# Will this change to a Trainium2 kernel pass its check?

The kernel runs 3 model parts in a row (unet, mamba780, pythia1b) on the 8 cores of one Trainium2 chip. It is written with Tile and Bass and kept as a source tree under src/, which a build step joins into one file. The check builds it, runs it in the instruction-level simulator with the race detector on, and compares the outputs with a reference. The source before the change passes.

## The change

~~~diff
--- a/src/schedule.py
+++ b/src/schedule.py
@@ -1,3 +1,4 @@
+from concourse import mybir
 from src.common import arena, stream
 from src.common.exchange import GAIN, PIECES, arrival, on_rank0_wait, sends_done
 from src.common.kernel import BF
@@ -143,7 +144,7 @@
 def pythia_layer(k):
     b = k.ps
     k.sp.wait_ge(k.sem("mo.xp"), 1)
-    k.sp.wait_ge(k.sem("mg.r24"), 64)
+    k.sp.wait_ge(k.sem("mg.l"), 16 * 5)
     stream.issue(k, pythia.L_PO, pythia.out(k) + pythia.down(k, 1))
     m_output.sum24(k, b[6])
     rows.partial_send(k, 0)
@@ -218,8 +219,9 @@
         pythia_layer(k)
         last_rows(k, y1)
         k.sp.wait_ge(*stream.loaded(k, pythia.L_DN1))
-    store(k, k.outs[0], y0)
-    for j, i in enumerate(rows.BLOCKS):
-        store(k, k.outs[1][128 * i : 128 * i + 128], y1[j])
-    k.nc.sync.dma_start(out=k.outs[2], in_=k.sb["y2row"][:])
+    with k.tc.manual_schedule(engines={mybir.EngineType.SP}):
+        store(k, k.outs[0], y0)
+        for j, i in enumerate(rows.BLOCKS):
+            store(k, k.outs[1][128 * i : 128 * i + 128], y1[j])
+        k.nc.sync.dma_start(out=k.outs[2], in_=k.sb["y2row"][:])
 
~~~

## Review

The diff changes a wait in pythia_layer from mg.r24 at 64 to mg.l at 80 and puts the final stores under a manual schedule on SP. What stands around both hunks in src/schedule.py?

~~~text
$ cat -n src/schedule.py | sed -n '140,219p'
140	    load_table(k, SQRT)
141	    rows.partial_pe(k, 4, b[3], (k.sem("mg.out"), 3))
142	    rows.copy(k, 4, b[3])
143	def pythia_layer(k):
144	    b = k.ps
145	    k.sp.wait_ge(k.sem("mo.xp"), 1)
146	    k.sp.wait_ge(k.sem("mg.r24"), 64)
147	    stream.issue(k, pythia.L_PO, pythia.out(k) + pythia.down(k, 1))
148	    m_output.sum24(k, b[6])
149	    rows.partial_send(k, 0)
150	    rows.partial_pe(k, 5, b[1], (k.sem("mg.t"), 3))
151	    rows.copy(k, 5, b[1])
152	    rows.partial_send(k, 1)
153	    p_norm.mean(k, b[6][:, 312:336])
154	    rows.partial_pe(k, 6, b[2], (k.sem("mg.t"), 4))
155	    rows.copy(k, 6, b[2])
156	    rows.squares_scale(k)
157	    p_norm.variance(k, b[6][:, 336:360])
158	    load_table(k, EXP)
159	    rows.partial_pe(k, 7, b[7], rows.copied(k, 0))
160	    rows.partial_pe(k, 8, b[5], rows.copied(k, 1))
161	    p_norm.affine(k, 0, "ha")
162	    p_norm.affine(k, 1, "hm")
163	    p_output.begin(k)
164	    k.pe.wait_ge(*rows.copied(k, 2))
165	    for i, out in enumerate((b[4][:, 0:48], b[4][:, 48:96], b[6][:, 0:48])):
166	        p_qkv.project(k, i, out)
167	    rows.copy(k, 7, b[7])
168	    rows.copy(k, 8, b[5])
169	    rows.partial_send(k, 2)
170	    k.pe.wait_ge(*rows.copied(k, 3))
171	    p_qkv.finish(k, b[4][:, 0:96], b[6][:, 0:48], b[0])
172	    k.pe.wait_ge(*rows.copied(k, 5))
173	    p_attention.scores(k, b[3], b[1])
174	    p_attention.softmax(k, b[1])
175	    ffn.up(k, b[0], range(0, 4))
176	    k.pe.wait_ge(k.sem("pq.dv"), 3)
177	    p_attention.turn(k, b[3], b[4])
178	    p_attention.mix(k, b[6])
179	    ffn.up(k, b[0], range(4, 8))
180	    load_table(k, GELU)
181	    ffn.gelu(k, b[0])
182	    p_output.partial(k, b[1])
183	    p_output.send(k, b[1])
184	    on_rank0_wait(k, "un.rows", GAIN, "y0.ok")
185	def last_rows(k, y1):
186	    b = k.ps
187	    rows.finish(k, 0, b[2], rows.copied(k, 8))
188	    rows.send(k, y1[0], 0)
189	    rows.finish(k, 1, b[5])
190	    rows.send(k, y1[1], 1)
191	    rows.finish(k, 2, b[7])
192	    p_output.reduce_dve(k)
193	    rows.send(k, y1[2], 2)
194	    p_output.rows(k, b[0])
195	    for j in range(3):
196	        k.pool.wait_ge(k.sem(f"mo.own{j}"), 48)
197	        on_rank0_wait(k, f"mo.rows{j}", GAIN, f"y1.{j}")
198	    k.pool.wait_ge(k.sem("po.y"), 16)
199	    k.pool.wait_ge(k.sem("agl"), PIECES * 5)
200	    k.pool.wait_ge(k.sem("mg.l"), 16 * 10)
201	    k.pool.wait_ge(k.sem("mr.l"), 16 * 3)
202	    sends_done(k, 4)
203	def store(k, out, dram):
204	    with k.tc.If(k.rank(k.sp) == 0):
205	        k.nc.sync.dma_start(out=out, in_=dram[:, :])
206	def run(k):
207	    arena.place(k, unet.PLAN)
208	    arena.place(k, mamba.PLAN)
209	    arena.place(k, pythia.PLAN)
210	    arena.banks(k)
211	    y0 = k.nc.dram_tensor("y0_rows", [512, 1280], BF)
212	    y1 = [k.nc.dram_tensor(f"y1_rows{j}", [128, 1536], BF) for j in range(3)]
213	    with arena.section(k, "unet"):
214	        unet_layer(k)
215	    with arena.section(k, "mamba", [("y0.ok", [y0]), *((f"y1.{j}", [y1[j]]) for j in range(3))]):
216	        mamba_stream(k, y0)
217	        mamba_layer(k, y0)
218	        pythia_layer(k)
219	        last_rows(k, y1)
~~~

Lines 143-147 place the changed wait on SP just before the issue of L_PO, and line 200 waits on mg.l for 160 on Pool; those lines did not show how the stores are ordered. Which lines of src/ increment or wait on the semaphores mg.l and mg.r24 named in the diff, and which use mo.xp?

~~~text
$ grep -rnE 'mg\.|mo\.xp|L_PO\b|manual_schedule' src
src/mamba/output.py:12:    turn(k, [(dst, s["yT"][:, ch, 384 - LAST : 384]) for ch, dst in enumerate(rows)]).then_inc(k.sem("mo.xp"), 1)
src/mamba/output.py:14:    a.wait_ge(k.sem("mo.xp"), 1)
src/mamba/output.py:24:    turn(k, zip(columns(turned, 12, LAST), columns(x[:], 12))).then_inc(k.sem("mo.xp"), 1)
src/mamba/output.py:25:    a.wait_ge(k.sem("mo.xp"), 2)
src/mamba/output.py:30:    pe.wait_ge(k.sem("mg.t"), 1)
src/mamba/output.py:38:    here, sent = k.sem("mg.r24"), k.sem("mg.l")
src/mamba/output.py:39:    p.wait_ge(k.sem("mg.sq"), 1)
src/mamba/output.py:47:    pe.wait_ge(k.sem("mg.r24"), 64)
src/mamba/output.py:53:    v.wait_ge(k.sem("mg.r24"), 64)
src/mamba/rows.py:10:    deal(k, s["rx"][:, :, 0:1280], s["xt"][:, 0:3], "R (S a) i c -> S a i (R c)", k.sem("mr.x"), k.sem("mg.l"))
src/mamba/rows.py:26:    k.pool.wait_ge(k.sem("mg.sq"), 3)
src/mamba/rows.py:28:        deal(k, k.sb["ssr"][32 * n : 32 * n + ROWS], k.sb["ssq"][:], "R (S a) i -> S a R i", k.sem("mr.s"), k.sem("mg.l"))
src/mamba/rows.py:41:    for wait in ((k.sem("mg.t"), 2 + x // 3), *waits):
src/mamba/rows.py:53:    k.pool.wait_ge(k.sem("mg.r24"), 64)
src/mamba/gate.py:7:    k.act.activation(k.sb["sz"][:, c], bank[:, 0:MINE], ACT.Identity, scale=k.sb["rst"][:, c : c + 1]).then_inc(k.sem("mg.z"), 1)
src/mamba/gate.py:9:    k.act.wait_ge(k.sem("mg.z"), 3 - c)
src/mamba/gate.py:10:    k.act.activation(k.sb["sz"][:, c], k.sb["sz"][:, c], ACT.Silu).then_inc(k.sem("mg.ac"), 1)
src/mamba/gate.py:14:    v.wait_ge(k.sem("mg.ac"), 3 - c)
src/mamba/gate.py:18:        v.tensor_tensor(s["ysum"][:, c - 1], y, s["ysum"][:, c - 1], ALU.add).then_inc(k.sem("mg.dv"), 1)
src/mamba/gate.py:19:        v.wait_ge(k.sem("mg.dv"), 3 - c)
src/mamba/gate.py:21:    v.tensor_tensor(s["mg"][:, c], y, s["sz"][:, c], ALU.mult).then_inc(k.sem("mg.out"), 1)
src/mamba/gate.py:22:    a.wait_ge(k.sem("mg.out"), 3 - c)
src/mamba/gate.py:24:        a.wait_ge(k.sem("mg.sq"), 2 - c)
src/mamba/gate.py:25:    a.activation(s["sqj"][:], s["mg"][:, c], ACT.Square, accum_out=s["ssq"][:, c : c + 1]).then_inc(k.sem("mg.sq"), 1)
src/mamba/gate.py:29:    pe.wait_ge(k.sem("mg.out"), n)
src/mamba/gate.py:30:    turn_blocks(k, zip(columns(b, 3), columns(s["mg"][:, c], 3))).then_inc(k.sem("mg.pe"), 1)
src/mamba/gate.py:31:    v.wait_ge(k.sem("mg.pe"), n)
src/mamba/gate.py:35:        v.tensor_tensor(s["gT24"][:, :, 0:24], src[:, :, 104:128], gain.to_broadcast([128, 3, 24]), ALU.mult).then_inc(k.sem("mg.t"), 1)
src/mamba/gate.py:36:    v.tensor_tensor(s["gT"][:, :, 128 * c : 128 * c + 128], src, gain.to_broadcast([128, 3, 128]), ALU.mult).then_inc(k.sem("mg.t"), 1)
src/pythia/output.py:6:from src.pythia.plan import L_DN0, L_DN1, L_PO
src/pythia/output.py:16:    pe.wait_ge(ring(k, L_PO), TURN * (L_PO // RING + 1))
src/pythia/output.py:34:    deal(k, s["rv"][:], s["po"][:].rearrange("p c t -> p (c t)"), "R p (S f) -> S p R f", k.sem("po.r"), k.sem("mg.l"))
src/pythia/output.py:49:    to_all(k, s["y2row"][:], s["y2s"][:], "R p c -> S p (R c)", k.sem("po.y"), k.sem("mg.l"))
src/pythia/plan.py:20:L_VP, L_UP0, L_UP1, L_DN0, L_PO, L_DN1 = range(MAMBA_LOADS, MAMBA_LOADS + 6)
src/schedule.py:98:    proj.gate(k, b[6], 1, "mg.z", 1)
src/schedule.py:103:    proj.gate(k, b[6], 0, "mg.z", 2)
src/schedule.py:122:    k.pe.wait_ge(k.sem("mg.t"), 2)
src/schedule.py:127:    rows.partial_pe(k, 1, b[5], (k.sem("mg.dv"), 2))
src/schedule.py:141:    rows.partial_pe(k, 4, b[3], (k.sem("mg.out"), 3))
src/schedule.py:145:    k.sp.wait_ge(k.sem("mo.xp"), 1)
(45 lines in all)
~~~

The grep answered: mg.l is passed at src/mamba/output.py:38, src/mamba/rows.py:10 and 28, and src/pythia/output.py:34 and 49; mg.r24 is waited on elsewhere at 64. How many increments of mg.l does the exchange at line 38 of src/mamba/output.py produce?

~~~text
$ cat -n src/mamba/output.py | sed -n '1,70p'
1	from src.common.exchange import to_all
2	from src.common.kernel import ALU, AXIS, BF
3	from src.common.roots import by_act
4	from src.common.stream import RING, TURN, ring
5	from src.common.turn import columns, turn
6	from src.mamba.config import EPS, INNER, LAST
7	from src.mamba.plan import L_O
8	def residual_rows(k, bank_a, bank_b):
9	    s, a = k.sb, k.act
10	    wide, fold, x = bank_a[:].bitcast(BF), bank_b[:].bitcast(BF), s["xrow"]
11	    rows = columns(wide[0:LAST], 8) + columns(fold[0:LAST], 2)
12	    turn(k, [(dst, s["yT"][:, ch, 384 - LAST : 384]) for ch, dst in enumerate(rows)]).then_inc(k.sem("mo.xp"), 1)
13	    by = x[:, 0:1280].rearrange("p (r q) -> p r q", q=160)
14	    a.wait_ge(k.sem("mo.xp"), 1)
15	    a.copy(by[:, :, 0:128], wide[0:LAST, 0:1024].rearrange("p (r q) -> p r q", q=128))
16	    for h in range(2):
17	        a.copy(by[:, :, 128 + h : 160 : 2], fold[0:LAST, 128 * h : 128 * h + 128].rearrange("p (r c) -> p r c", r=8)).then_inc(k.sem("mo.x"), 1)
18	    a.wait_ge(k.sem("mo.x"), 2)
19	    a.copy(x[:, 1280:1536], x[:, 0:256]).then_inc(k.sem("mo.x"), 1)
20	def residual_turn(k, bank):
21	    s, pe, a, x = k.sb, k.pe, k.act, k.sb["xrow"]
22	    turned = bank[:].bitcast(BF)[:, 0 : 12 * LAST]
23	    pe.wait_ge(k.sem("mo.x"), 3)
24	    turn(k, zip(columns(turned, 12, LAST), columns(x[:], 12))).then_inc(k.sem("mo.xp"), 1)
25	    a.wait_ge(k.sem("mo.xp"), 2)
26	    a.copy(s["xres"][:].rearrange("p c t -> p (c t)"), turned).then_inc(k.sem("mo.x"), 1)
27	def partial24(k, bank):
28	    s, pe, a, p = k.sb, k.pe, k.act, k.pool
29	    pe.wait_ge(ring(k, L_O), TURN * (L_O // RING + 1))
30	    pe.wait_ge(k.sem("mg.t"), 1)
31	    for m in range(3):
32	        for n in range(3):
33	            mm = pe.matmul(bank[32 * n : 32 * n + 32, :], s["gT24"][:, m], s["wor"][:, m, 512 * n : 512 * n + 512], start=(m == 0), stop=(m == 2),
34	                           tile_position=(0, 32 * n))
35	    mm.then_inc(k.sem("mo.pe24"), 1)
36	    a.wait_ge(k.sem("mo.pe24"), 1)
37	    a.copy(s["p24"][:], bank[0:96, :]).then_inc(k.sem("mo.p24"), 1)
38	    here, sent = k.sem("mg.r24"), k.sem("mg.l")
39	    p.wait_ge(k.sem("mg.sq"), 1)
40	    to_all(k, s["ssg24"][:].unsqueeze(2), s["ssq"][128 - LAST : 128, 2:3], "R p i -> S p R i", here, sent)
41	    p.wait_ge(k.sem("mo.p24"), 1)
42	    for n in range(3):
43	        to_all(k, s["r24"][:, :, 512 * n : 512 * n + 512], s["p24"][32 * n : 32 * n + LAST, :], "R (h a) c -> S (R a) h c", here, sent, h=2)
44	def sum24(k, bank):
45	    s, pe, v, dv = k.sb, k.pe, k.dve, k.sem("mo.dv24")
46	    bank_s = bank[:, 12 * LAST : 13 * LAST]
47	    pe.wait_ge(k.sem("mg.r24"), 64)
48	    for ch in range(12):
49	        for h in range(2):
50	            mm = pe.matmul(bank[:, LAST * ch : LAST * ch + LAST], s["r24"][:, h, 128 * ch : 128 * ch + 128], s["pick"][0:96, 32 + 24 * h : 56 + 24 * h],
51	                           start=(h == 0), stop=(h == 1))
52	    mm.then_inc(k.sem("mo.pe24"), 1)
53	    v.wait_ge(k.sem("mg.r24"), 64)
54	    v.tensor_reduce(s["rs24"][:], s["ssg24"][:], AXIS.X, ALU.add).then_inc(dv, 1)
55	    v.wait_ge(dv, 1)
56	    v.tensor_scalar(s["dgs"][:], s["eye"][0:LAST, 0:LAST], s["rs24"][:], None, ALU.mult).then_inc(dv, 1)
57	    pe.wait_ge(dv, 2)
58	    pe.matmul(bank_s, s["ones_f"][0:LAST, :], s["dgs"][:]).then_inc(k.sem("mo.pe24"), 1)
59	    v.wait_ge(k.sem("mo.pe24"), 3)
60	    v.tensor_scalar(s["rsb"][:], bank_s, 1.0 / INNER, EPS, ALU.mult, ALU.add).then_inc(dv, 1)
61	    by_act(k, s["rsb"][:], dv, 3, k.sem("mo.rs"), 1)
62	    v.wait_ge(dv, 4)
63	    y = bank[:, 0 : 12 * LAST].rearrange("p (c t) -> p c t", t=LAST)
64	    v.tensor_tensor(s["xf"][:], y, s["rsb"][:].unsqueeze(1).to_broadcast([128, 12, LAST]), ALU.mult).then_inc(dv, 1)
65	    v.wait_ge(dv, 5)
66	    v.wait_ge(k.sem("mo.x"), 4)
67	    v.tensor_tensor(s["xT"][:, 0:12], s["xf"][:], s["xres"][:], ALU.add).then_inc(dv, 1)
~~~

The grep pointed to src/mamba/rows.py:10 and 28 as two more users of mg.l. How many dealt exchanges come from them, on which engine, and what do they wait for?

~~~text
$ cat -n src/mamba/rows.py | sed -n '1,80p'
1	from src.common.exchange import deal, to_rank0
2	from src.common.kernel import ALU, AXIS
3	from src.common.roots import by_pool
4	from src.mamba.config import CH, EPS, INNER, ROWS
5	BLOCKS = (2, 1, 0)
6	WHO = "ddadaaaaa"
7	def residual(k):
8	    s, p = k.sb, k.pool
9	    p.wait_ge(k.sem("un.y"), 4)
10	    deal(k, s["rx"][:, :, 0:1280], s["xt"][:, 0:3], "R (S a) i c -> S a i (R c)", k.sem("mr.x"), k.sem("mg.l"))
11	def repeat(k):
12	    k.pool.wait_ge(k.sem("mr.x"), 16)
13	    k.pool.tensor_copy(k.sb["rx"][:, :, 1280:CH], k.sb["rx"][:, :, 0:256]).then_inc(k.sem("mr.dup"), 1)
14	def spread(k, j, bank, *waits):
15	    s, i = k.sb, BLOCKS[j]
16	    for wait in ((k.sem("mr.dup"), 1), *waits):
17	        k.pe.wait_ge(*wait)
18	    for n in range(3):
19	        mm = k.pe.matmul(bank[32 * n : 32 * n + 32, :], s["eye_bf"][0:ROWS, 0:32], s["rx"][:, i, 512 * n : 512 * n + 512], tile_position=(0, 32 * n))
20	    mm.then_inc(k.sem("mr.sp"), 1)
21	    k.act.wait_ge(k.sem("mr.sp"), j + 1)
22	    k.act.copy(s["rxs"][:, i], bank[0:96, :]).then_inc(k.sem("mr.rx"), 1)
23	def squares_begin(k):
24	    k.pool.memset(k.sb["ssr"][:], 1.0)
25	def squares_send(k):
26	    k.pool.wait_ge(k.sem("mg.sq"), 3)
27	    for n in range(3):
28	        deal(k, k.sb["ssr"][32 * n : 32 * n + ROWS], k.sb["ssq"][:], "R (S a) i -> S a R i", k.sem("mr.s"), k.sem("mg.l"))
29	def squares_scale(k):
30	    v, dv, rs = k.dve, k.sem("mr.dv"), k.sb["rs"][:]
31	    v.wait_ge(k.sem("mr.s"), 48)
32	    v.tensor_reduce(rs, k.sb["ssr"][:].rearrange("p r i -> p i r"), AXIS.X, ALU.add).then_inc(dv, 1)
33	    v.wait_ge(dv, 1)
34	    v.tensor_scalar(rs, rs, 1.0 / INNER, EPS, ALU.mult, ALU.add).then_inc(dv, 1)
35	    k.pool.wait_ge(dv, 2)
36	    by_pool(k, rs).then_inc(k.sem("mr.pool"), 1)
37	def copied(k, x):
38	    return k.sem(f"mr.e{WHO[x]}"), WHO[: x + 1].count(WHO[x])
39	def partial_pe(k, x, bank, *waits):
40	    s, pe, i, n = k.sb, k.pe, BLOCKS[x // 3], x % 3
41	    for wait in ((k.sem("mg.t"), 2 + x // 3), *waits):
42	        pe.wait_ge(*wait)
43	    for m in range(3):
44	        mm = pe.matmul(bank[:], s["gT"][:, m, 128 * i : 128 * i + 128], s["wor"][:, m, 512 * n : 512 * n + 512], start=(m == 0), stop=(m == 2))
45	    mm.then_inc(k.sem("mr.pe"), 1)
46	def copy(k, x, bank):
47	    j, n = x // 3, x % 3
48	    eng = {"a": k.act, "d": k.dve}[WHO[x]]
49	    dst = (k.sb["pb"][:, j] if j < 2 else k.sb["pb2"][:])[:, 512 * n : 512 * n + 512]
50	    eng.wait_ge(k.sem("mr.pe"), x + 1)
51	    (eng.copy if WHO[x] == "a" else eng.tensor_copy)(dst, bank[:]).then_inc(copied(k, x)[0], 1)
52	def partial_send(k, j):
53	    k.pool.wait_ge(k.sem("mg.r24"), 64)
54	    for x in range(3 * j, 3 * j + 3):
55	        k.pool.wait_ge(*copied(k, x))
56	    deal(k, k.sb["rb"][:, BLOCKS[j]], k.sb["pb"][:, j] if j < 2 else k.sb["pb2"][:], "R (S a) c -> S (R a) c", k.sem(f"mr.r{j}"), k.sem("mr.l"))
57	def finish(k, j, bank, *waits):
58	    s, pe, v, i = k.sb, k.pe, k.dve, BLOCKS[j]
59	    for wait in ((k.sem(f"mr.r{j}"), 16), *waits):
60	        pe.wait_ge(*wait)
61	    for n in range(3):
62	        mm = pe.matmul(bank[32 * n : 32 * n + 32, :], s["pick"][:, 0:32], s["rb"][:, i, 512 * n : 512 * n + 512], tile_position=(0, 32 * n))
63	    mm.then_inc(k.sem("mr.fin"), 1)
64	    for wait in ((k.sem("mr.fin"), j + 1), (k.sem("mr.pool"), 1), (k.sem("mr.rx"), 3)):
65	        v.wait_ge(*wait)
66	    v.scalar_tensor_tensor(s["yb"][0:96, i], bank[0:96, :], s["rs"][:, i : i + 1], s["rxs"][:, i], ALU.mult, ALU.add).then_inc(k.sem("mr.y"), 1)
67	def send(k, dram, j):
68	    out = dram.rearrange("(s a) c -> s a c", s=8)
69	    def moves(r):
70	        return [(out[r, :, 512 * n : 512 * n + 512], k.sb["yb"][32 * n : 32 * n + ROWS, BLOCKS[j]]) for n in range(3)]
71	    k.pool.wait_ge(k.sem("mr.y"), j + 1)
72	    k.act.wait_ge(k.sem("mr.y"), j + 1)
73	    for dst, src in moves(0):
74	        k.act.dma_start(out=dst, in_=src).then_inc(k.sem(f"mo.own{j}"), 16)
75	    to_rank0(k, moves, f"mo.rows{j}")
~~~

Both reads answered: output.py:40-43 give four sends and rows.py:27-28 three more that count on mg.l, besides rows.py:10, while rows.py:53 keeps Pool behind mg.r24. A local count of 80 could be met by several mixtures, and says nothing of arrivals from peers. In what order does src/schedule.py call residual, partial24 and squares_send?

~~~text
$ cat -n src/schedule.py | sed -n '62,141p'
62	def mamba_layer(k, y0):
63	    b = k.ps
64	    k.pe.wait_ge(k.sem("pk.ac"), 6)
65	    output.turn_rows(k)
66	    norm.squares(k)
67	    proj.first(k, (b[3], b[1], b[2]))
68	    proj.dt(k, b[0])
69	    norm.sums(k, b[7])
70	    proj.channels(k, b[4], 128)
71	    decay.steps(k, b[0])
72	    proj.channels(k, b[5], 256)
73	    decay.cumulate(k, b[0])
74	    decay.fades(k, 0, b[7])
75	    norm.spread(k, b[6])
76	    m_conv.pad(k)
77	    decay.fades(k, 1, b[0])
78	    for x in (2, 0, 1, 3, 4):
79	        m_conv.scale(k, x)
80	    decay.fades(k, 2, b[7])
81	    m_conv.taps(k, 0)
82	    decay.fades(k, 3, b[0])
83	    m_conv.taps(k, 1)
84	    decay.fades(k, 4, b[7])
85	    proj.gate(k, b[6], 2, "mn.dv", 2)
86	    gate.copy_z(k, 2, b[6])
87	    k.pool.wait_ge(k.sem("mj.pe"), 6)
88	    rows.residual(k)
89	    output.send_rows(k, y0)
90	    stream.issue_by(k.pool, k.sem("w.qkv"), pythia.attention(k, "kv"))
91	    rows.repeat(k)
92	    for x in (2, 3, 4):
93	        m_conv.taps(k, x)
94	    load_table(k, SILU)
95	    for x in range(5):
96	        m_conv.activate(k, x)
97	    ssd.link(k, b[7])
98	    proj.gate(k, b[6], 1, "mg.z", 1)
99	    gate.copy_z(k, 1, b[6])
100	    ssd.turn(k)
101	    ssd.values(k)
102	    k.pe.wait_ge(k.sem("mf.ac"), 16)
103	    proj.gate(k, b[6], 0, "mg.z", 2)
104	    gate.copy_z(k, 0, b[6])
105	    gate.silu(k, 2)
106	    k.pe.wait_ge(k.sem("mf.ac"), 18)
107	    ssd.states(k, b[7], b[0])
108	    for c in (1, 0):
109	        gate.silu(k, c)
110	    ssd.inside(k, 2, b[4])
111	    rows.spread(k, 0, b[1])
112	    rows.spread(k, 1, b[2])
113	    ssd.carried(k, 2, b[7])
114	    gate.gate(k, 2, b[4])
115	    ssd.inside(k, 1, b[5])
116	    ssd.carried_pe(k, 1, b[0])
117	    ssd.inside(k, 0, b[3])
118	    rows.spread(k, 2, b[1], (k.sem("mr.rx"), 1))
119	    gate.turn(k, 2, b[6])
120	    ssd.carried_dve(k, 1, b[0])
121	    m_output.partial24(k, b[7])
122	    k.pe.wait_ge(k.sem("mg.t"), 2)
123	    k.pe.wait_ge(k.sem("ms.dv"), 13)
124	    m_output.residual_rows(k, b[4], b[6])
125	    gate.gate(k, 1, b[5])
126	    rows.partial_pe(k, 0, b[7], (k.sem("mo.p24"), 1))
127	    rows.partial_pe(k, 1, b[5], (k.sem("mg.dv"), 2))
128	    p_prep.gains(k)
129	    rows.copy(k, 0, b[7])
130	    rows.copy(k, 1, b[5])
131	    m_output.residual_turn(k, b[0])
132	    gate.turn(k, 1, b[1])
133	    gate.gate(k, 0, b[3])
134	    rows.partial_pe(k, 2, b[4], (k.sem("mo.x"), 3))
135	    gate.turn(k, 0, b[2])
136	    rows.copy(k, 2, b[4])
137	    rows.squares_send(k)
138	    rows.partial_pe(k, 3, b[0], (k.sem("mo.x"), 4))
139	    rows.copy(k, 3, b[0])
140	    load_table(k, SQRT)
141	    rows.partial_pe(k, 4, b[3], (k.sem("mg.out"), 3))
~~~

Line 147 of src/schedule.py issues load L_PO after the changed wait, and to_all and deal take two semaphores. What do to_all, deal and their arrival and sent counts mean in src/common/exchange.py, from which src/schedule.py imports?

~~~text
$ cat -n src/common/exchange.py | sed -n '1,80p'
1	from concourse.replica_groups import get_cc_xor_peer_info
2	from src.common.kernel import CORES
3	PIECES = 64
4	def to_all(k, dst, src, pattern, arrived, local, **sizes):
5	    return k.pool.remote_dma_broadcast_einops(dst, src, remote_sem=arrived, local_sem=local, repeat=pattern, sizes=sizes or None)
6	def deal(k, dst, src, pattern, arrived, local):
7	    return k.pool.remote_dma_broadcast_einops(dst, src, remote_sem=arrived, local_sem=local, rearrange=pattern)
8	def arrival(k, n, piece):
9	    return k.sem(f"ag{n % 2}{piece}")
10	def gather160(k, n, buf, wide, fold, cut, sem, value):
11	    width = wide.shape[1]
12	    js = width // 128
13	    local = k.sem("agl")
14	    def straight(piece, a, b):
15	        to_all(k, buf[:, 0:8, a:b], wide[:, a:b], "R p t -> S p R t", arrival(k, n, piece), local)
16	    k.pool.wait_ge(sem, value - 1)
17	    straight("A", 0, cut)
18	    k.pool.wait_ge(sem, value)
19	    for h in range(2):
20	        to_all(k, buf[:, 8 + h, 0:width], fold[h : 32 * js : 2, :], "R (j c) t -> S (R c) (j t)", arrival(k, n, "F"), local, j=js)
21	    straight("B", cut, width)
22	def engines(rank):
23	    mask = get_cc_xor_peer_info(rank, rank).peer_dma_mask
24	    return [e for e in range(16) if mask >> e & 1]
25	GAIN = sum(len(engines(r)) for r in range(1, CORES))
26	def to_rank0(k, moves, sem):
27	    for arm in k.pool.switch_core_id(n=128):
28	        r = arm.logical % CORES
29	        if r == 0:
30	            k.pool.nop()
31	            continue
32	        peer = get_cc_xor_peer_info(arm.logical, r)
33	        assert peer.peer_dma_mask == sum(1 << e for e in engines(r))
34	        todo = moves(r)
35	        for i, (dst, src) in enumerate(todo):
36	            mask = sum(1 << e for e in engines(r)[i :: len(todo)])
37	            k.pool.remote_dma(dst, src, k.sem(sem), k.sem("p2p"), peer.peer_pid, peer.peer_routing_id, mask)
38	def on_rank0_wait(k, sem, value, ready):
39	    for arm in k.pool.switch_core_id(n=128):
40	        if arm.logical % CORES == 0:
41	            k.pool.wait_ge(k.sem(sem), value)
42	        else:
43	            k.pool.nop()
44	    k.pool.nop().then_inc(k.sem(ready), 1)
45	def sends_done(k, calls):
46	    for arm in k.pool.switch_core_id(n=128):
47	        r = arm.logical % CORES
48	        if r:
49	            k.pool.wait_ge(k.sem("p2p"), calls * len(engines(r)))
50	        else:
51	            k.pool.nop()
~~~

The stream.issue call of line 147 takes L_PO, pythia.out and pythia.down; the lines read so far did not show what memory they fill. What does src/pythia/plan.py state about the tiles and loads?

~~~text
$ grep -rnE . src/pythia/plan.py
1:from src.common.arena import pack
2:from src.common.kernel import BF, F32, P
3:from src.mamba.plan import L_KP, LOADS as MAMBA_LOADS
4:from src.pythia.config import CHUNKS, HEAD, NROWS, OWN, TOK, UP
5:PLAN = pack("PK", 0, [("kT", (P, 2, TOK, 128), BF), ("pwq", (P, CHUNKS, HEAD), BF), ("pwk", (P, CHUNKS, HEAD), BF), ("pwv", (P, CHUNKS, HEAD), BF),
6:                      ("vp", (P, TOK, HEAD), BF)])
7:PLAN += pack("MA", 0, [("kp", (P, TOK, HEAD), BF)])
8:PLAN += pack("UW", 0, [("wup", (P, CHUNKS, 128 * UP), BF)])
9:PLAN += [("wdown", (P, UP, 2048), BF, "MW", 0), ("pwo", (P, 2, 2048), BF, "MW", 32768)]
10:PLAN += pack("SPARE", 3584, [("prow", (NROWS, 128), BF), ("pcol", (P, NROWS), F32), ("rot", (64, 64), BF)])
11:PLAN += pack("UA", 1280, [("y2row", (TOK, 2048), BF)])
12:PLAN += pack("UA", 6400, [
13:    ("xT", (P, CHUNKS, TOK), BF), ("ha", (P, CHUNKS, TOK), BF), ("hm", (P, CHUNKS, TOK), BF), ("pgain", (P, 4, CHUNKS, TOK), BF), ("pt1", (P, CHUNKS, TOK), BF),
14:    ("xf", (P, OWN, TOK), F32), ("xsq", (P, OWN, TOK), BF), ("xh", (P, OWN, TOK), BF), ("rsb", (P, TOK), F32), ("lnm", (P, TOK), F32), ("lnr", (P, TOK), F32),
15:    ("dgs", (TOK, TOK), F32), ("qk", (P, 2, 2, TOK), BF), ("vT", (P, 2, TOK), F32), ("prod", (P, 2, TOK), F32), ("sS", (P, TOK), F32),
16:    ("pe1", (TOK, 130), BF), ("pT", (P, TOK), BF), ("dg2", (TOK, 2, TOK), F32), ("rp", (P, 2, TOK), F32), ("mixT", (P, 2, TOK), BF),
17:    ("upb", (P, UP, TOK), F32), ("hid", (P, UP, TOK), BF), ("eye8", (P, 128), BF)])
18:PLAN += pack("MA", 0, [("rv", (P, 8, 2 * TOK), F32), ("po", (P, CHUNKS, TOK), F32), ("ysl", (P, 2, TOK), F32),
19:                          ("y2s", (TOK, HEAD), BF), ("smx", (TOK, 4), F32)])
20:L_VP, L_UP0, L_UP1, L_DN0, L_PO, L_DN1 = range(MAMBA_LOADS, MAMBA_LOADS + 6)
21:def _thirds(dst, src, cuts):
22:    return [(dst[:, a:b], src[:, a:b]) for a, b in zip(cuts, cuts[1:])]
23:def _rows(x):
24:    return x.rearrange("(k p) n -> p k n", p=128)
25:def early(k):
26:    past = k.ins["pythia1b_k_past"].rearrange("b o s e -> s (b o) e")
27:    return [_thirds(k.sb["kp"], past, (0, 8, 16, 24))]
28:def attention(k, names):
29:    return [(k.sb[f"pw{x}"][:], _rows(k.ins[f"pythia1b_w_{x}"])) for x in names]
30:def values(k):
31:    return [_thirds(k.sb["vp"], k.ins["pythia1b_v_past"].rearrange("b o s e -> s (b o) e"), (0, 8, 16, 24))]
32:def up(k, half):
33:    cuts = (0, 3, 6, 8) if half == 0 else (8, 11, 14, 16)
34:    return [_thirds(k.sb["wup"], _rows(k.ins["pythia1b_w_up"]), cuts)]
35:def down(k, half):
36:    cuts = (0, 2, 3, 4) if half == 0 else (4, 6, 7, 8)
37:    return [_thirds(k.sb["wdown"], _rows(k.ins["pythia1b_w_down"]), cuts)]
38:def out(k):
39:    o, w = _rows(k.ins["pythia1b_w_o"]), k.sb["pwo"]
40:    return [[(w[:, 0], o[:, 0]), (w[:, 1, 0:1024], o[:, 1, 0:1024]), (w[:, 1, 1024:2048], o[:, 1, 1024:2048])]]
~~~

The plan answered: pwo lies at MW 32768 and wdown at MW 0; out fills the former and down(k, 1) chunks 4 to 8 of the latter. Pool calls residual, partial24 and squares_send in that order at lines 88, 121 and 137. Which mamba tiles lie in MW, and do r24, p24, ssg24 or wor reach these bytes?

~~~text
$ grep -rnE . src/mamba/plan.py
1:from concourse import bass
2:from src.common.arena import pack
3:from src.common.kernel import BF, F32, P
4:from src.mamba.config import BC, CH, CHUNKS, EXTRA, HEADS, LAST, MINE, ROWS, U, WIDTH
5:from src.unet.plan import LOADS as UNET_LOADS
6:KC = CHUNKS + EXTRA
7:PLAN = pack("CONST", 4096, [("tri", (P, 128), F32), ("ones_f", (P, 128), F32), ("mask4", (P, 512), BF), ("mask_f", (P, 512), F32)])
8:PLAN += pack("MW", 0, [("wub", (P, KC, WIDTH), BF), ("wz", (P, KC, MINE), BF), ("wdt", (P, KC, HEADS), BF)])
9:PLAN += pack("CONST", 1632, [("tri_bf", (P, 128), BF), ("dah", (P, 18), BF), ("dal", (P, 18), BF), ("gT24", (P, 3, 32), BF)])
10:PLAN += pack("MO", 0, [("wor", (P, 3, CH), BF)])
11:PLAN += pack("UG", 0, [("rx", (ROWS, 3, CH), BF), ("r24", (96, 2, CH), BF), ("link", (P, 384), BF), ("put2", (P, 2, 128), BF), ("pb", (P, 2, CH), BF),
12:                       ("ssg24", (LAST, 8), F32), ("ssr", (96, 8, 3), F32)])
13:PLAN += pack("UG", 9216, [("yb", (P, 3, 512), BF)])
14:PLAN += pack("UG", 15360, [("p24", (96, 512), BF)])
15:PLAN += pack("MA", 7680, [("rb", (P, 3, CH), BF)])
16:PLAN += pack("UA", 6400, [
17:    ("E", (P, 18, 128), BF), ("vald", (P, 3, MINE), BF), ("vald2", (P, 2, MINE), BF), ("S1", (P, MINE), BF), ("S2", (P, MINE), BF),
18:    ("ysum", (P, 2, MINE), F32)])
19:PLAN += pack("UA", 19456, [("wcol", (P, 10), BF), ("pick", (P, 80), BF)])
20:PLAN += pack("UA", 2560, [("xrow", (LAST, CH), BF), ("xres", (P, 12, LAST), BF)])
21:PLAN += pack("MA", 0, [("sq", (P, CHUNKS, 384), BF)])
22:PLAN += pack("MA", 0, [("sz", (P, 3, MINE), BF), ("mg", (P, 3, MINE), BF), ("gT", (P, 3, 384), BF), ("sqj", (P, MINE), BF)])
23:PLAN += pack("MA", 7680, [("Rb", (P, 384), F32), ("uS", (P, 5, 392), BF), ("valT", (P, 3, 384), BF), ("putT", (P, 384), BF), ("getT", (P, 384), BF)])
24:PLAN += pack("MA", 16992, [
25:    ("dg", (P, 20, 128), BF), ("dskip", (P, 3, 128), BF), ("mvrow", (17, 128), BF), ("trow", (4, 640), BF), ("brow3", (1, 18), BF),
26:    ("gcol", (P, 17), F32), ("tapc", (P, 20), F32), ("b18", (P, 18), F32), ("skc", (P, 3), F32), ("rst", (P, 3), F32),
27:    ("dx", (P, 18), F32), ("dl", (P, 18), F32), ("dt", (P, 18), F32), ("da", (P, 18), F32), ("na", (P, 6), F32), ("nrl", (P, 18), F32),
28:    ("tot", (P, 18), F32), ("er", (P, 18), F32), ("de", (P, 18), F32), ("et", (P, 18), F32), ("ssq", (P, 3), F32),
29:    ("rs", (96, 3), F32), ("rs24", (24, 1), F32), ("pickx", (P, 80), F32)])
30:PLAN += pack("UG", 12288, [("pb2", (P, CH), BF)])
31:PLAN += pack("MA", 16992, [("rxs", (96, 3, 512), BF)])
32:FIRST = UNET_LOADS
33:L_U, L_UX, L_BC, L_BCX, L_Z, L_ZX, L_KP, L_O = range(FIRST, FIRST + 8)
34:LOADS = FIRST + 8
35:def _rows(dst, src):
36:    by = src.rearrange("(r q) n -> r q n", q=160)
37:    return [(dst[:, 0:8], src.rearrange("(r q) n -> q r n", q=160)[0:128])] + [(dst[:, 8 + h], by[:, 128 + h : 160 : 2]) for h in range(2)]
38:def _extra(dst, src):
39:    last = src[1408:1440].rearrange("(c h) n -> c h n", h=2)
40:    return [(dst[:, 10], src[1280:1408]), (dst[0:96, 11], src[1440:1536]), (dst[0:16, 12:14], last)]
(65 lines in all)
~~~

Line 147 of src/schedule.py goes through stream.issue, and the last lines printed did not show its waits. Which queue carries the loads, and how do issue, ring and loaded order a load?

~~~text
$ grep -rnE . src/common/stream.py
1:RING = 8
2:TURN = 48
3:def ring(k, i):
4:    return k.sem(f"w{i % RING}")
5:def loaded(k, i):
6:    return ring(k, i), TURN * (i // RING + 1)
7:def issue(k, first, loads):
8:    for i, parts in enumerate(loads, first):
9:        assert len(parts) == 3
10:        if i >= RING:
11:            k.sp.wait_ge(ring(k, i), TURN * (i // RING))
12:        for dst, src in parts:
13:            k.sp.dma_start(out=dst, in_=src).then_inc(ring(k, i), 16)
14:def issue_by(eng, sem, parts):
15:    for dst, src in parts:
16:        eng.dma_start(out=dst, in_=src).then_inc(sem, 16)
~~~

The diff wraps the stores in manual_schedule with SP alone, and the grep over src/ had no hit inside its printed part for the sections that run opens. What do arena.section, its ready list and place do with the schedule and with the ordering of y0, y1 and y2row?

~~~text
$ grep -rnE . src/common/arena.py
1:from contextlib import contextmanager
2:from src.common.kernel import BF, F32, P
3:BASE, END = 16640, 229344
4:SIZES = dict(CONST=8192, UW=33280, UG=23040, UA=19968, MO=9216, PK=49152, MA=27648, MW=29696, YT=7680, SPARE=4832)
5:START, _at = {}, BASE
6:for _name, _size in SIZES.items():
7:    START[_name] = _at
8:    _at += _size
9:assert _at <= END and not any(x % 256 for x in START.values()), START
10:def pack(region, byte, tensors):
11:    rows = []
12:    for name, shape, dtype in tensors:
13:        size = 2 if dtype == BF else 4
14:        for n in shape[1:]:
15:            size *= n
16:        rows.append((name, shape, dtype, region, byte))
17:        byte += (size + 31) // 32 * 32
18:    assert byte <= SIZES[region], (region, name, byte)
19:    return rows
20:def place(k, plan):
21:    for name, shape, dtype, region, byte in plan:
22:        k.sb[name] = k.nc.alloc_sbuf_tensor_at(name, list(shape), dtype, offset=START[region] + byte)
23:def banks(k):
24:    for i in range(8):
25:        k.ps[i] = k.nc.alloc_psum_tensor(f"bank{i}", [P, 512], F32)
26:@contextmanager
27:def section(k, name, ready=(), engines=("pe", "act", "dve", "pool", "sp")):
28:    k.sb.touched, k.ps.touched, done = frozenset(), frozenset(), {}
29:    with k.tc.tile_critical(name=name, done=done):
30:        yield
31:        tiles = [t[:] for t in (*(k.sb[n] for n in sorted(k.sb.touched)), *(k.ps[i] for i in sorted(k.ps.touched)))]
32:        for e in engines:
33:            fin = k.sem(f"{name}.{e}")
34:            getattr(k, e).nop().then_inc(fin, 1)
35:            done[(fin, 1)] = tiles
36:        for sem, tensors in ready:
37:            done[(k.sem(sem), 1)] = [t[:] for t in tensors]
~~~

The three listings answered: by the SIZES table, pwo at MW 32768 to 40960 runs past MW (29696) and YT (7680) into SPARE bytes 0 to 3584, wdown chunks reach YT 3072; r24, p24 and ssg24 are in UG and wor in MO. Which tensors of src/ are tenants of YT and SPARE, where is xt, and who reads those names?

~~~text
$ grep -rnE '"(YT|SPARE|MW)"|"(xt|yT|trw|spare|xrow)"|_at\(' src
src/mamba/proj.py:5:    y, w = k.sb["yT"], k.sb["wub"]
src/mamba/proj.py:10:    y, w = k.sb["yT"], k.sb["wdt"]
src/mamba/proj.py:16:    whole(k, bank[:, 0:384], lambda ch: k.sb["wub"][:, ch, U + at : U + at + 128], lambda ch: k.sb["yT"][:, ch], k.sem("mj.pe"))
src/mamba/proj.py:18:    y, w = k.sb["yT"], k.sb["wz"]
src/mamba/norm.py:8:    y, sq = k.sb["yT"], k.sb["sq"]
src/mamba/output.py:10:    wide, fold, x = bank_a[:].bitcast(BF), bank_b[:].bitcast(BF), s["xrow"]
src/mamba/output.py:12:    turn(k, [(dst, s["yT"][:, ch, 384 - LAST : 384]) for ch, dst in enumerate(rows)]).then_inc(k.sem("mo.xp"), 1)
src/mamba/output.py:21:    s, pe, a, x = k.sb, k.pe, k.act, k.sb["xrow"]
src/mamba/rows.py:10:    deal(k, s["rx"][:, :, 0:1280], s["xt"][:, 0:3], "R (S a) i c -> S a i (R c)", k.sem("mr.x"), k.sem("mg.l"))
src/mamba/plan.py:8:PLAN += pack("MW", 0, [("wub", (P, KC, WIDTH), BF), ("wz", (P, KC, MINE), BF), ("wdt", (P, KC, HEADS), BF)])
src/mamba/plan.py:20:PLAN += pack("UA", 2560, [("xrow", (LAST, CH), BF), ("xres", (P, 12, LAST), BF)])
src/pythia/plan.py:9:PLAN += [("wdown", (P, UP, 2048), BF, "MW", 0), ("pwo", (P, 2, 2048), BF, "MW", 32768)]
src/pythia/plan.py:10:PLAN += pack("SPARE", 3584, [("prow", (NROWS, 128), BF), ("pcol", (P, NROWS), F32), ("rot", (64, 64), BF)])
src/common/arena.py:22:        k.sb[name] = k.nc.alloc_sbuf_tensor_at(name, list(shape), dtype, offset=START[region] + byte)
src/unet/output.py:15:    gather160(k, 4, s["yT"], s["x0"][:, 0:384], s["x1"], CUT, y, 2)
src/unet/output.py:22:    v.tensor_copy(s["xt"][:, :, 0:128], bank[:, 0:512].rearrange("p (i c) -> p i c", i=4)).then_inc(y, 1)
src/unet/output.py:23:    v.tensor_copy(s["xt"][:, :, 128:160], bank[:, 512:640].rearrange("p (j c) -> p j c", j=4)).then_inc(y, 1)
src/unet/output.py:28:    k.sp.dma_start(out=rows_view(dram)[:, :, 0:MINE], in_=k.sb["xt"][:]).then_inc(k.sem("un.own"), 16)
src/unet/output.py:31:    to_rank0(k, lambda r: [(rows_view(dram)[:, :, MINE * r : MINE * r + MINE], k.sb["xt"][:])], "un.rows")
src/unet/plan.py:18:    ("xt", (P, 4, MINE), BF, "UA", 0),
src/unet/plan.py:55:    ("yT", (P, CHUNKS, 384), BF, "YT", 0),
src/unet/load.py:15:    k.sp.dma_start(out=s["xt"][:], in_=ins["unet_x"].rearrange("(i p) c -> p i c", p=128)).then_inc(ld, 16)
src/unet/load.py:53:    turn_blocks(k, [(dst, s["xt"][:, i, 0:128]) for i, dst in enumerate(columns(wide, 4))])
src/unet/load.py:55:        mm = pe.transpose(fold[32 * i : 32 * i + 32, 0:128], s["xt"][:, i, 128:160], eye[:], tile_position=(0, 32 * i))
~~~

The grep answered: xt is placed at UA 0, yT at YT 0, SPARE has a packed tenant at 3584 in src/pythia/plan.py; the yT and wz reads on PE precede mo.xp. Open are the mg.l mixture and the scheduled stores. What do docs/ state on waits that different increments can meet, and on manual_schedule?

~~~text
$ grep -rnE 'manual_schedule|[Ss]emaphore race|sem.*(race|ambig|unordered|out of order)|(race|ambig|unordered|out of order|complet.*order).*sem' docs
(library or docs, not printed)
~~~

The docs grep answered in part: in a manual_schedule region the listed engine keeps the written order while Tile still adds the data waits, so the stores should be safe. It did not show the rule on mixed increments. On the lines read, mg.l at 80 has eight possible senders before any later gate; does the check reject that wait?

## Verdict

1. The change makes SP wait for mg.l at 80 instead of mg.r24 at 64 before it issues L_PO, and keeps the final stores in written order on SP.
2. Memory: pwo and wdown chunks 4 to 8 cover MW from 16384, YT and SPARE up to 3584. Old tenants wub, wz, wdt and yT are read by PE; the yT turn of output.py:12 raises mo.xp, and schedule.py:98 and 103 place the gate projections before it. The mo.xp wait is kept. r24, p24 and ssg24 lie in UG and wor in MO. No overwrite that lost its wait was found; SPARE below 3584 showed no packed tenant in the grep.
3. Stores: the documentation says Tile still adds the data waits in such a region, and the outputs' readiness comes from arena.py:33-37. No cycle was seen.
4. Count: rows.py:10 gives one send on mg.l, output.py:40-43 four, so 16 * 5 = 80. squares_send (schedule.py:137, rows.py:26-28) gives three more after a wait for mg.sq alone. Nothing read makes those three wait for the first five to complete; SP does not hold Pool. Pool's mg.r24 wait at rows.py:53 comes after them. Up to eight sends can be in flight, so 80 can be met by another mixture. mg.r24 had four senders for 64, hence no such mixture.
5. This weighs most: likely a semaphore race. How the detector treats sends of one queue was not read and stays open.

Forecast: semaphore race.

## The check

~~~text
tile_stack_unet_mamba780_pythia1b.py: 39 modules, 1858 lines
E   concourse.bass_interp.WorkerRaceCondition: Worker process crashed during simulation: 2 (exit code 1), 5 (exit code -15), 6 (exit code 1)
E   Worker 2 raised bass_rust.SemaphoreRace: Pool (I-2566) increments semaphore 180 from 80 to 96 and is not ordered after SP (I-2586)'s wait for it >= 80, which can be met by Pool (I-2016) (incremented it to 16), Pool (I-2475) (incremented it to 32), Pool (I-2477) (incremented it to 48), Pool (I-2478) (incremented it to 64), Pool (I-2479) (incremented it to 80) and also by Pool (I-2475) (incremented it to 32), Pool (I-2477) (incremented it to 48), Pool (I-2478) (incremented it to 64), Pool (I-2479) (incremented it to 80) and this update: on hardware the wait may pass after either.
E   (The other workers' errors are in this exception's `raised`, and on stderr.)
1 failed
~~~

## Finding the cause

The check answered: SemaphoreRace on semaphore 180, where an increment from 80 to 96 is not ordered after SP's wait for 80. It likely is mg.l. A cure could count the squares sends of rows.py:28 on mr.l; who else uses or waits on mr.l, and how does k.sem create names?

~~~text
$ grep -rnE 'mr\.l|mg\.l|def sem\b|alloc_semaphore' src
src/mamba/output.py:38:    here, sent = k.sem("mg.r24"), k.sem("mg.l")
src/mamba/rows.py:10:    deal(k, s["rx"][:, :, 0:1280], s["xt"][:, 0:3], "R (S a) i c -> S a i (R c)", k.sem("mr.x"), k.sem("mg.l"))
src/mamba/rows.py:28:        deal(k, k.sb["ssr"][32 * n : 32 * n + ROWS], k.sb["ssq"][:], "R (S a) i -> S a R i", k.sem("mr.s"), k.sem("mg.l"))
src/mamba/rows.py:56:    deal(k, k.sb["rb"][:, BLOCKS[j]], k.sb["pb"][:, j] if j < 2 else k.sb["pb2"][:], "R (S a) c -> S (R a) c", k.sem(f"mr.r{j}"), k.sem("mr.l"))
src/pythia/output.py:34:    deal(k, s["rv"][:], s["po"][:].rearrange("p c t -> p (c t)"), "R p (S f) -> S p R f", k.sem("po.r"), k.sem("mg.l"))
src/pythia/output.py:49:    to_all(k, s["y2row"][:], s["y2s"][:], "R p c -> S p (R c)", k.sem("po.y"), k.sem("mg.l"))
src/schedule.py:147:    k.sp.wait_ge(k.sem("mg.l"), 16 * 5)
src/schedule.py:201:    k.pool.wait_ge(k.sem("mg.l"), 16 * 10)
src/schedule.py:202:    k.pool.wait_ge(k.sem("mr.l"), 16 * 3)
src/common/kernel.py:20:    def sem(self, name):
src/common/kernel.py:22:            self.sems[name] = self.tc.alloc_semaphore(name.replace(".", "_"))
~~~

The sends of src/pythia/output.py:34 and 49 also count on mg.l. Are they ordered behind the arrival of L_PO, and so behind SP's wait for 80?

~~~text
$ cat -n src/pythia/output.py | sed -n '1,55p'
1	from src.common.exchange import deal, to_all
2	from src.common.kernel import ALU, AXIS
3	from src.common.stream import RING, TURN, ring
4	from src.common.turn import columns, turn
5	from src.pythia.config import B_DOWN, B_O, CHUNKS, HEAD, TOK, UP
6	from src.pythia.plan import L_DN0, L_DN1, L_PO
7	def begin(k):
8	    k.dve.tensor_scalar(k.sb["eye8"][:], k.sb["eye"][:], 0.125, None, ALU.mult).then_inc(k.sem("po.dv"), 1)
9	    b = k.sb["pcol"]
10	    k.dve.tensor_tensor(b[:, B_O : B_O + 2], b[:, B_O : B_O + 2], b[:, B_DOWN : B_DOWN + 2], ALU.add).then_inc(k.sem("po.dv"), 1)
11	def partial(k, bank):
12	    s, pe = k.sb, k.pe
13	    pe.wait_ge(k.sem("po.dv"), 1)
14	    pe.wait_ge(k.sem("pn.ac"), 1)
15	    pe.matmul(bank[:, 0 : TOK * CHUNKS], s["eye8"][:], s["xT"][:].rearrange("p c t -> p (c t)"), start=True, stop=False, skip_group_check=True)
16	    pe.wait_ge(ring(k, L_PO), TURN * (L_PO // RING + 1))
17	    pe.wait_ge(k.sem("pa.dv"), 11)
18	    for o in range(CHUNKS):
19	        for m in range(2):
20	            pe.matmul(bank[:, TOK * o : TOK * o + TOK], s["pwo"][:, m, 128 * o : 128 * o + 128], s["mixT"][:, m], start=False, stop=False, skip_group_check=True)
21	    for load in (L_DN0, L_DN1):
22	        pe.wait_ge(ring(k, load), TURN * (load // RING + 1))
23	    pe.wait_ge(k.sem("pf.ac"), 1)
24	    for o in range(CHUNKS):
25	        for j in range(UP):
26	            mm = pe.matmul(bank[:, TOK * o : TOK * o + TOK], s["wdown"][:, j, 128 * o : 128 * o + 128], s["hid"][:, j], start=False,
27	                           stop=(j == UP - 1), skip_group_check=True)
28	    mm.then_inc(k.sem("po.pe"), 1)
29	def send(k, bank):
30	    s, v, p, dv = k.sb, k.dve, k.pool, k.sem("po.dv")
31	    v.wait_ge(k.sem("po.pe"), 1)
32	    v.tensor_copy(s["po"][:].rearrange("p c t -> p (c t)"), bank[:, 0 : TOK * CHUNKS]).then_inc(dv, 1)
33	    p.wait_ge(dv, 3)
34	    deal(k, s["rv"][:], s["po"][:].rearrange("p c t -> p (c t)"), "R p (S f) -> S p R f", k.sem("po.r"), k.sem("mg.l"))
35	def reduce_dve(k):
36	    s, v, dv = k.sb, k.dve, k.sem("po.dv")
37	    v.wait_ge(k.sem("po.r"), 16)
38	    v.tensor_reduce(s["ysl"][:].rearrange("p m t -> p (m t)"), s["rv"][:].rearrange("p r f -> p f r"), AXIS.X, ALU.add).then_inc(dv, 1)
39	    v.wait_ge(dv, 4)
40	    bias = s["pcol"][:, B_O : B_O + 2].unsqueeze(2).to_broadcast([128, 2, TOK])
41	    v.tensor_tensor(s["ysl"][:], s["ysl"][:], bias, ALU.add).then_inc(dv, 1)
42	def rows(k, bank):
43	    s, pe, v, p, dv = k.sb, k.pe, k.dve, k.pool, k.sem("po.dv")
44	    pe.wait_ge(dv, 5)
45	    turn(k, [(dst, s["ysl"][:, m]) for m, dst in enumerate(columns(bank[0:TOK], 2))]).then_inc(k.sem("po.pe"), 1)
46	    v.wait_ge(k.sem("po.pe"), 2)
47	    v.tensor_copy(s["y2s"][:], bank[0:TOK, 0:HEAD]).then_inc(dv, 1)
48	    p.wait_ge(dv, 6)
49	    to_all(k, s["y2row"][:], s["y2s"][:], "R p c -> S p (R c)", k.sem("po.y"), k.sem("mg.l"))
~~~

The race message gives instruction numbers of Pool and SP for semaphore 180. Which lines of src/ does check.log name for them, so that the 80 to 96 increment is tied to its source line?

~~~text
$ grep -rnE 'I-2566|I-2586|SemaphoreRace|rows\.py|output\.py' check.log
29:bass_rust.SemaphoreRace: Pool (I-2566) increments semaphore 180 from 80 to 96 and is not ordered after SP (I-2586)'s wait for it >= 80, which can be met by Pool (I-2016) (incremented it to 16), Pool (I-2475) (incremented it to 32), Pool (I-2477) (incremented it to 48), Pool (I-2478) (incremented it to 64), Pool (I-2
43:bass_rust.SemaphoreRace: Pool (I-2566) increments semaphore 180 from 80 to 96 and is not ordered after SP (I-2586)'s wait for it >= 80, which can be met by Pool (I-2016) (incremented it to 16), Pool (I-2475) (incremented it to 32), Pool (I-2477) (incremented it to 48), Pool (I-2478) (incremented it to 64), Pool (I-2
57:bass_rust.SemaphoreRace: Pool (I-2566) increments semaphore 180 from 80 to 96 and is not ordered after SP (I-2586)'s wait for it >= 80, which can be met by Pool (I-2016) (incremented it to 16), Pool (I-2475) (incremented it to 32), Pool (I-2477) (incremented it to 48), Pool (I-2478) (incremented it to 64), Pool (I-2
72:E   Worker 2 raised bass_rust.SemaphoreRace: Pool (I-2566) increments semaphore 180 from 80 to 96 and is not ordered after SP (I-2586)'s wait for it >= 80, which can be met by Pool (I-2016) (incremented it to 16), Pool (I-2475) (incremented it to 32), Pool (I-2477) (incremented it to 48), Pool (I-2478) (incremented
~~~

The lookups answered: mr.l is counted by rows.py:56 and waited on at schedule.py:202, names are allocated on first use at kernel.py:22, and pythia/output.py:34 follows L_PO through the PE wait at line 16. The lines of check.log that the grep printed name no source line in their printed part. Does moving the three squares sends to mr.l, with both final totals adjusted, cure the race?

The message names Pool I-2566, which raises semaphore 180 from 80 to 96 without being ordered after SP's wait for 80. The semaphore is likely mg.l: the first five increments match rows.py:10 and the four sends of mamba/output.py:40-43. The next one in Pool's order is the first of three sends in squares_send, rows.py:28, traced at schedule.py:137. That code waits for mg.sq alone, not for the five sends or for SP, so it can complete ahead of one of them, and 80 is met by either mixture. Line 147 of the changed schedule.py sets this off. The two later sends, pythia/output.py:34 and 49, follow L_PO through line 16 there and so follow SP's wait.

~~~diff
--- a/src/mamba/rows.py
+++ b/src/mamba/rows.py
@@ -25,7 +25,7 @@
 def squares_send(k):
     k.pool.wait_ge(k.sem("mg.sq"), 3)
     for n in range(3):
-        deal(k, k.sb["ssr"][32 * n : 32 * n + ROWS], k.sb["ssq"][:], "R (S a) i -> S a R i", k.sem("mr.s"), k.sem("mg.l"))
+        deal(k, k.sb["ssr"][32 * n : 32 * n + ROWS], k.sb["ssq"][:], "R (S a) i -> S a R i", k.sem("mr.s"), k.sem("mr.l"))
 def squares_scale(k):
     v, dv, rs = k.dve, k.sem("mr.dv"), k.sb["rs"][:]
     v.wait_ge(k.sem("mr.s"), 48)
--- a/src/schedule.py
+++ b/src/schedule.py
@@ -198,8 +198,8 @@
         on_rank0_wait(k, f"mo.rows{j}", GAIN, f"y1.{j}")
     k.pool.wait_ge(k.sem("po.y"), 16)
     k.pool.wait_ge(k.sem("agl"), PIECES * 5)
-    k.pool.wait_ge(k.sem("mg.l"), 16 * 10)
-    k.pool.wait_ge(k.sem("mr.l"), 16 * 3)
+    k.pool.wait_ge(k.sem("mg.l"), 16 * 7)
+    k.pool.wait_ge(k.sem("mr.l"), 16 * 6)
     sends_done(k, 4)
 def store(k, out, dram):
     with k.tc.If(k.rank(k.sp) == 0):
~~~

The kernel should pass: before SP's wait mg.l has five senders for 80, and its other two senders come after L_PO. The final waits cover 7 and 6 sends. The chief remaining risk is an overwrite by L_PO that mg.r24 guarded unseen.

~~~text
tile_stack_unet_mamba780_pythia1b.py: 39 modules, 1858 lines
Relative error of output 0 in the simulator: 2.766e-03
Relative error of output 1 in the simulator: 4.697e-03
Relative error of output 2 in the simulator: 5.477e-03
1 passed
~~~

The fix was run again with one part left out at a time (lines of the changed kernel):
- src/mamba/rows.py:28: needed; without it: E   concourse.bass_interp.WorkerRaceCondition: Worker process crashed during simulation: 2 (exit code 1), 3 (exit code 1), 4 (exit code 1), 5 (exit code 1), 8 (exit code 1)
- src/schedule.py:201: needed; without it: E   concourse.bass_interp.DeadlockException: Deadlock detected!

## Why

The changed src/schedule.py made SP wait for mg.l at 80. The send of src/mamba/rows.py:10 and the four of src/mamba/output.py:40-43 reach that count. The three sends of squares_send, rows.py:28, also counted on mg.l, and nothing ordered them after SP's wait. The check raised SemaphoreRace on Pool's increment from 80 to 96, naming two sets of increments that could meet the wait. With these sends on mr.l and both final totals adjusted, the kernel passed; with rows.py:28 left unchanged, five workers crashed under WorkerRaceCondition. In these runs, SP's wait for mg.l at 80 failed where a sixth send on mg.l was not ordered after it, and held where both later ones followed load L_PO, issued after the wait; the source before the change had no SP wait on mg.l.

Read before the verdict: src/schedule.py:140-219, src/mamba/output.py:1-70, src/mamba/rows.py:1-80, src/schedule.py:62-141, src/common/exchange.py:1-80.
